# Will this change to a Trainium2 kernel pass its check?

The kernel runs 3 model parts in a row (pythia1b, helium, granmoe) on the 8 cores of one Trainium2 chip. It is written with Tile and Bass and kept as a source tree under src/, which a build step joins into one file. The check builds it, runs it in the instruction-level simulator with the race detector on, and compares the outputs with a reference. The source before the change passes.

## The change

~~~diff
--- a/src/common/exchange.py
+++ b/src/common/exchange.py
@@ -2,11 +2,11 @@
 from concourse.replica_groups import get_dma_mask_from_physical, logical_to_physical_core_id
 from src.common.order import Mark
 from src.common.shapes import CORES, OWN
-NODE_CORES = 128
+NODE_CORES, ALL_ENGINES = 128, 16
 class Port:
     def __init__(self, k, name):
         self.arrived, self.sent = (k.tc.alloc_semaphore(f"{kind}_{name}") for kind in ("arrived", "sent"))
-        self.total, self.to_root = 0, False
+        self.total, self.own = 0, k.pool.remote_dma_broadcast_local_sem_inc
 def _open(k, name, after):
     port = k.ports[name] = Port(k, name)
     k.hold(k.pool, *after)
@@ -28,23 +28,21 @@
                 k.pool.remote_dma(to(rank), source, port.arrived, port.sent, root.pnc, root.rid, mask)
             if rank:
                 k.pool.sem_inc(port.arrived, sum(_engines(r) for r in range(CORES)) * len(transfers))
-        for port, (_, transfers, _) in zip(ports, jobs):
-            k.pool.wait_ge(port.sent, _engines(rank) * len(transfers))
+            if _engines(rank) < ALL_ENGINES:
+                k.pool.sem_inc(port.sent, (ALL_ENGINES - _engines(rank)) * len(transfers))
         assert mask.bit_count() == _engines(rank)
     for port, (name, transfers, _) in zip(ports, jobs):
-        port.total = sum(_engines(r) for r in range(CORES)) * len(transfers)
-        port.to_root = True
+        port.total, port.own = sum(_engines(r) for r in range(CORES)) * len(transfers), ALL_ENGINES * len(transfers)
         k.ports[name] = port
 def all_sent(k):
-    for name, port in k.ports.items():
-        if not port.to_root:
-            k.hold(k.pool, sent(k, name))
+    for name in k.ports:
+        k.hold(k.pool, sent(k, name))
 def _engines(rank):
-    return 16 if rank < CORES // 2 else 8
+    return ALL_ENGINES if rank < CORES // 2 else 8
 def arrival(k, name):
     return Mark(k.ports[name].arrived, k.ports[name].total, None)
 def sent(k, name):
-    return Mark(k.ports[name].sent, k.pool.remote_dma_broadcast_local_sem_inc, None)
+    return Mark(k.ports[name].sent, k.ports[name].own, None)
 def signal(k, name, *after):
     port = _open(k, name, after)
     inst = k.pool.remote_sem_update_broadcast(port.arrived, port.sent)
--- a/src/granmoe/plan.py
+++ b/src/granmoe/plan.py
@@ -6,10 +6,10 @@
     ("k_past", "act", 36864, (ROWS, SEQS, LANES * HEAD), BF16, "front", "up"),
     ("v_stage", "w3", 28672, (ROWS, SEQS, LANES * HEAD), BF16, "gate_up", "gate_up"),
     ("v_past", "w3", 16384, (NEW + 1, LANES, SEQS * HEAD), BF16, "gate_up", "decode"),
-    ("g_wq", "act", 27648, (P, TILES, 2 * HEAD), BF16, "front", "up"),
-    ("g_wk", "act", 29696, (P, TILES, HEAD), BF16, "front", "up"),
-    ("g_wv", "act", 30720, (P, TILES, HEAD), BF16, "front", "up"),
-    ("f_tmp", "act", 31744, (P, 2, TILES * HEAD), F32, "front", "up"),
+    ("g_wq", "act", 49152, (P, TILES, 2 * HEAD), BF16, "front", "attend"),
+    ("g_wk", "act", 51200, (P, TILES, HEAD), BF16, "front", "attend"),
+    ("g_wv", "act", 52224, (P, TILES, HEAD), BF16, "front", "attend"),
+    ("f_tmp", "act", 53248, (P, 2, TILES * HEAD), F32, "front", "attend"),
     ("g_wo", "w2", 28672, (P, 2, 1024), BF16, "gate_up", "final"),
     ("keys_t", "act", 49152, (P, PAIRS, COLUMNS), BF16, "up", "decode"),
     ("f_q", "act", 57984, (P, TILES, 2, 2 * HEAD), BF16, "front", "decode"),
--- a/src/granmoe/prepare.py
+++ b/src/granmoe/prepare.py
@@ -33,8 +33,7 @@
     k.hold(k.pool, k.keys_made)
     k.keys_repeated = k.done("pool", k.pool.tensor_copy(k.a["keys_t"][:, :, PAST:], k.a["keys_t"][:, :, : COLUMNS - PAST]))
 def clear_parts(k):
-    k.hold(k.pool, k.gate_up_done, k.joined[-1], k.now("pool"))
-    k.parts_cleared = k.done("pool", k.pool.memset(k.a["recv_z"], 0.0))
+    k.parts_cleared = k.done("dve", k.dve.memset(k.a["recv_z"], 0.0))
 def sort_values(k, lanes):
     k.hold(k.dve, k.loaded["v_stage"])
     if LANES - 1 in lanes:
@@ -44,23 +43,24 @@
         k.values_made = k.done("dve", k.dve.tensor_copy(k.a["v_past"][:ROWS, lane].rearrange("p (b e) -> p b e", b=SEQS), source))
 def _turned(k, w, out):
     by_cos, by_sin = (k.a["f_tmp"][:, n, :].rearrange("p (d h e) -> p d h e", d=TILES, h=2) for n in range(2))
+    k.hold(k.dve, k.now("dve"))
     for n, product in enumerate((by_cos, by_sin)):
         trig = k.a["g_trig"][:, n, :].unsqueeze(1).unsqueeze(1).broadcast_to([P, TILES, 2, 32])
-        last = k.pool.tensor_tensor(product, w.rearrange("p d (h e) -> p d h e", h=2), trig, ALU.mult)
-    k.settle("pool", last)
+        yield k.done("dve", k.dve.tensor_tensor(product, w.rearrange("p d (h e) -> p d h e", h=2), trig, ALU.mult))
     c, s = by_cos, by_sin
-    k.pool.tensor_tensor(c[:, :, 0, :], c[:, :, 0, :], s[:, :, 1, :], ALU.subtract)
-    k.settle("pool", k.pool.tensor_tensor(c[:, :, 1, :], c[:, :, 1, :], s[:, :, 0, :], ALU.add))
-    k.hold(k.pool, _gained(k, k.a["f_tmp"][:, 0, :].rearrange("p (d m) -> p d m", d=TILES), out))
+    k.hold(k.dve, k.now("dve"))
+    yield k.done("dve", k.dve.tensor_tensor(c[:, :, 0, :], c[:, :, 0, :], s[:, :, 1, :], ALU.subtract))
+    yield k.done("dve", k.dve.tensor_tensor(c[:, :, 1, :], c[:, :, 1, :], s[:, :, 0, :], ALU.add))
+    k.hold(k.dve, k.now("dve"))
+    yield from _gained(k, k.a["f_tmp"][:, 0, :].rearrange("p (d m) -> p d m", d=TILES), out)
 def _gained(k, w, out):
     gain = k.a["gains"][:, GAIN_G : GAIN_G + TILES].unsqueeze(2).broadcast_to([P, TILES, HEAD])
     for copy in range(2):
-        last = k.pool.tensor_tensor(out[:, :, copy * HEAD : (copy + 1) * HEAD], w, gain, ALU.mult)
-    return k.done("pool", last)
+        yield k.done("dve", k.dve.tensor_tensor(out[:, :, copy * HEAD : (copy + 1) * HEAD], w, gain, ALU.mult))
 def fold_weights(k):
-    k.hold(k.pool, k.gains_made, k.loaded["g_wq"], k.loaded["g_wk"], k.loaded["g_wv"])
+    k.hold(k.dve, k.gains_made, k.small["rest"].now(), k.loaded["g_wq"], k.loaded["g_wk"], k.loaded["g_wv"])
     for g in range(2):
-        _turned(k, k.a["g_wq"][:, :, g * HEAD : (g + 1) * HEAD], k.a["f_q"][:, :, g, :])
-    _turned(k, k.a["g_wk"], k.a["f_k"])
-    _gained(k, k.a["g_wv"], k.a["f_v"])
+        yield from _turned(k, k.a["g_wq"][:, :, g * HEAD : (g + 1) * HEAD], k.a["f_q"][:, :, g, :])
+    yield from _turned(k, k.a["g_wk"], k.a["f_k"])
+    yield from _gained(k, k.a["g_wv"], k.a["f_v"])
 
--- a/src/helium/body.py
+++ b/src/helium/body.py
@@ -1,8 +1,9 @@
 from src.common.exchange import arrival, sent
 from src.common.fold import rows_from_tiles
+from src.granmoe import prepare
 from src.helium import down, gate_up, norm
 from src.pythia1b import finish
-FOLD_AT = (4, 5)
+FOLD_AT = (3, 4)
 def gate_and_up(k):
     k.act.preload_act_table_set("natural_log_exp_and_others")
     k.joined, k.squared = [None] * 7, [None, None]
@@ -31,6 +32,7 @@
         k.hold(engine, sent(k, "part_b"))
     banks = {d: 4 + n % 4 for n, d in enumerate(tiles)}
     if 0 in banks:
+        prepare.clear_parts(k)
         for d in (0, 1):
             down.product(k, d, banks[d], range(6))
     for d in tiles:
--- a/src/pythia1b/prompt.py
+++ b/src/pythia1b/prompt.py
@@ -1,5 +1,6 @@
 from src.common import vectors
 from src.common.shapes import P
+from src.granmoe import prepare
 from src.pythia1b import attend, mlp, norm, project, rope, spread
 UP_BANKS = (6, 1, 0, 2, 3, 4, 1, 0)
 def warm(k, count, bank=0):
@@ -64,8 +65,12 @@
     for f in (6, 7):
         mlp.gelu(k, f, 1, UP_BANKS[f], filled[f])
 def down_second_half(k):
+    steps = prepare.fold_weights(k)
     for d in range(16):
         bank = 4 + d % 4
         mlp.keep_part(k, d, "send_b", bank, mlp.down(k, d, 1, bank))
+        if d > 1:
+            for _ in range(1 + d % 2):
+                next(steps, None)
     k.parts_b = (k.now("act"), k.now("dve"))
 
--- a/src/pythia1b/second.py
+++ b/src/pythia1b/second.py
@@ -5,6 +5,7 @@
 BEFORE = 5
 KEY_BANKS = (4, 5, 6, 7)
 def turn_keys(k):
+    k.hold(k.dve, k.now("dve"))
     transposed = [prepare.transpose_keys(k, group, bank) for group, bank in enumerate(KEY_BANKS)]
     for group, bank in enumerate(KEY_BANKS):
         prepare.keep_keys(k, group, bank, transposed[group])
--- a/src/schedule.py
+++ b/src/schedule.py
@@ -18,7 +18,7 @@
         section.finish("w_o w_down", k.down_a_done)
         section.finish("x w_v w_q w_k h_a h_m", k.up_done)
         section.finish("w_gate", k.gate_up_done)
-        section.finish("g_wq g_wk g_wv f_tmp bias_raw", k.now("pool"))
+        section.finish("bias_raw", k.now("pool"))
         k.hold(k.sp, arrival(k, "part_h1"))
         store.rows_landed(k, section, "rows_b", "rows_b")
         store.rows_landed(k, section, "rows_a", "rows_a")
@@ -45,10 +45,8 @@
     prompt.attention_and_up(k)
     k.hold(k.pool, k.softmax_done)
     project.clear(k)
-    prepare.fold_weights(k)
-    exchange.signal(k, "folded", k.now("pool"))
     prompt.down_second_half(k)
-    exchange.scatter_parts(k, "part_b", "send_b", "recv_b", *k.parts_b, arrival(k, "folded"))
+    exchange.scatter_parts(k, "part_b", "send_b", "recv_b", *k.parts_b)
     second.turn_keys(k)
     exchange.signal(k, "turned", k.keys_read)
     prepare.repeat_keys(k)
@@ -66,7 +64,6 @@
     rows_b = exchange.rows_job(k, "rows_b", "piece_b", "rows_b", k.piece_b, arrival(k, "part_a"))
     rows_a = exchange.rows_job(k, "rows_a", "piece_a", "rows_a", k.piece_a)
     exchange.to_root(k, [rows_b, rows_a])
-    prepare.clear_parts(k)
     k.shared = {}
     h_body.down_tiles(k, range(8))
     exchange.gather(k, "x", k.a["send_x"], k.a["recv_x"], *k.shared.values(), arrival(k, "gated"), k.parts_cleared)
~~~

## Review

The change rewrites the sent semaphore count in src/common/exchange.py, moves buffers in src/granmoe/plan.py and drops waits. What do the order and the signals in src/schedule.py look like before the change?

~~~text
$ cat -n src/schedule.py | sed -n '1,80p'
1	from src.common import consts, exchange, store, vectors
2	from src.common.exchange import arrival
3	from src.granmoe import body as g_body
4	from src.granmoe import finish as g_finish
5	from src.granmoe import load as g_load
6	from src.granmoe import prepare, project
7	from src.helium import body as h_body
8	from src.helium import load as h_load
9	from src.pythia1b import finish, load, prompt, second
10	def run(k):
11	    with k.open("constants", ends=("pool",)):
12	        consts.emit(k)
13	        prepare.constants(k)
14	    with k.open("stack") as section:
15	        layer_one(k)
16	        layer_two(k)
17	        layer_three(k)
18	        section.finish("w_o w_down", k.down_a_done)
19	        section.finish("x w_v w_q w_k h_a h_m", k.up_done)
20	        section.finish("w_gate", k.gate_up_done)
21	        section.finish("g_wq g_wk g_wv f_tmp bias_raw", k.now("pool"))
22	        k.hold(k.sp, arrival(k, "part_h1"))
23	        store.rows_landed(k, section, "rows_b", "rows_b")
24	        store.rows_landed(k, section, "rows_a", "rows_a")
25	    store.prompt_rows(k, 1, "rows_b")
26	    store.prompt_rows(k, 0, "rows_a")
27	    with k.open("final") as section:
28	        store.rows_landed(k, section, "rows_h", "rows_h")
29	        g_finish.fold(k, 1)
30	        exchange.all_sent(k)
31	    store.helium_rows(k)
32	    store.decoded(k)
33	def layer_one(k):
34	    vectors.load_gains(k)
35	    k.stream.feed(load.prompt(k))
36	    projections = load.projections(k)
37	    k.stream.feed(projections[:1], k.loaded["x0"])
38	    k.stream.feed(projections[1:2], k.loaded["x1"])
39	    k.stream.feed(projections[2:] + load.up(k))
40	    vectors.load_rest(k)
41	    k.stream.feed(load.out(k) + g_load.projections(k) + g_load.past(k, "k_past", "k_past"))
42	    prompt.front(k)
43	    prompt.projections(k)
44	    k.stream.feed(h_load.gate(k) + h_load.up_low(k), k.k_filled)
45	    prompt.attention_and_up(k)
46	    k.hold(k.pool, k.softmax_done)
47	    project.clear(k)
48	    prepare.fold_weights(k)
49	    exchange.signal(k, "folded", k.now("pool"))
50	    prompt.down_second_half(k)
51	    exchange.scatter_parts(k, "part_b", "send_b", "recv_b", *k.parts_b, arrival(k, "folded"))
52	    second.turn_keys(k)
53	    exchange.signal(k, "turned", k.keys_read)
54	    prepare.repeat_keys(k)
55	    second.up_first_half(k, range(second.BEFORE))
56	    k.folded_b = finish.fold_on_pe(k, 1, "recv_b", "own_b", 4, arrival(k, "part_b"))
57	    exchange.gather(k, "y", exchange.flat(k.a["own_b"]), k.a["recv_y"], *k.folded_b, arrival(k, "turned"))
58	    second.up_first_half(k, range(second.BEFORE, 8))
59	    k.stream.feed(h_load.up_high(k) + h_load.down(k), arrival(k, "y"), exchange.sent(k, "y"), k.up_done)
60	    second.down_first_half(k)
61	    k.stream.feed(g_load.past(k, "v_past", "v_stage") + g_load.output(k), k.down_a_done)
62	    exchange.scatter_parts(k, "part_a", "send_a", "recv_a", *k.parts_a)
63	def layer_two(k):
64	    h_body.gate_and_up(k)
65	    exchange.signal(k, "gated", k.gate_up_done, k.piece_a)
66	    rows_b = exchange.rows_job(k, "rows_b", "piece_b", "rows_b", k.piece_b, arrival(k, "part_a"))
67	    rows_a = exchange.rows_job(k, "rows_a", "piece_a", "rows_a", k.piece_a)
68	    exchange.to_root(k, [rows_b, rows_a])
69	    prepare.clear_parts(k)
70	    k.shared = {}
71	    h_body.down_tiles(k, range(8))
72	    exchange.gather(k, "x", k.a["send_x"], k.a["recv_x"], *k.shared.values(), arrival(k, "gated"), k.parts_cleared)
73	    h_body.down_tiles(k, range(8, 16, 2))
74	    prepare.sort_values(k, (0, 1))
75	    exchange.scatter_lane(k, "part_h0", "send_h", 0, "recv_h0", *k.parts_h)
76	    h_body.down_tiles(k, range(9, 16, 2))
77	    prepare.sort_values(k, (2, 3))
78	    exchange.scatter_lane(k, "part_h1", "send_h", 1, "recv_h1", *k.parts_h)
79	def layer_three(k):
80	    g_body.decode(k)
~~~

The memory plan in src/granmoe/plan.py is edited by the change, with g_wq, g_wk, g_wv and f_tmp moved inside act. Which tensors share those byte ranges, and for which stages do they live?

~~~text
$ cat -n src/granmoe/plan.py | sed -n '1,60p'
1	from src.common.arena import BF16, F32
2	from src.common.shapes import P
3	from src.granmoe.config import COLUMNS, HEAD, LANES, NEW, PADDED, PAIRS, ROWS, SEQS, TILES
4	SMALL = 8192
5	BUFFERS = [
6	    ("k_past", "act", 36864, (ROWS, SEQS, LANES * HEAD), BF16, "front", "up"),
7	    ("v_stage", "w3", 28672, (ROWS, SEQS, LANES * HEAD), BF16, "gate_up", "gate_up"),
8	    ("v_past", "w3", 16384, (NEW + 1, LANES, SEQS * HEAD), BF16, "gate_up", "decode"),
9	    ("g_wq", "act", 27648, (P, TILES, 2 * HEAD), BF16, "front", "up"),
10	    ("g_wk", "act", 29696, (P, TILES, HEAD), BF16, "front", "up"),
11	    ("g_wv", "act", 30720, (P, TILES, HEAD), BF16, "front", "up"),
12	    ("f_tmp", "act", 31744, (P, 2, TILES * HEAD), F32, "front", "up"),
13	    ("g_wo", "w2", 28672, (P, 2, 1024), BF16, "gate_up", "final"),
14	    ("keys_t", "act", 49152, (P, PAIRS, COLUMNS), BF16, "up", "decode"),
15	    ("f_q", "act", 57984, (P, TILES, 2, 2 * HEAD), BF16, "front", "decode"),
16	    ("f_k", "act", 62080, (P, TILES, 2 * HEAD), BF16, "front", "decode"),
17	    ("f_v", "act", 64128, (P, TILES, 2 * HEAD), BF16, "front", "decode"),
18	    ("recv_z", "w1", 45056, (P, 8, 256), BF16, "hdown", "final"),
19	    ("g_trig", "const", 3264, (P, 2, 32), BF16, "front", "final"),
20	    ("parity", "const", 2816, (P, PAIRS, 2, 2), F32, "front", "final"),
21	    ("pick_new", "const", 3008, (NEW + 1, P), BF16, "front", "final"),
22	    ("g_x", "const", 3392, (P, TILES, PADDED), BF16, "up", "decode"),
23	    ("g_sq", "w1", SMALL + 512, (P, TILES, SEQS), BF16, "hdown", "decode"),
24	    ("g_root", "w1", SMALL + 896, (P, SEQS), F32, "hdown", "decode"),
25	    ("g_mask", "w1", SMALL + 992, (P, PAIRS, 2, 2), F32, "hdown", "decode"),
26	    ("g_q", "w1", SMALL + 1184, (P, PAIRS, 2, 2), BF16, "hdown", "decode"),
27	    ("g_ktmp", "w1", SMALL + 1280, (P, PAIRS, 2), F32, "hdown", "decode"),
28	    ("g_v", "w1", SMALL + 1376, (P, SEQS), F32, "hdown", "decode"),
29	    ("g_top", "w1", SMALL + 1472, (P, 2, 48), F32, "hdown", "decode"),
30	    ("g_diff", "w1", SMALL + 1856, (P, LANES, 48), F32, "hdown", "decode"),
31	    ("g_p", "w1", SMALL + 2624, (P, LANES, 48), BF16, "hdown", "decode"),
32	    ("g_tmp", "w1", SMALL + 3008, (P, 3, 48), F32, "hdown", "decode"),
33	    ("g_mix", "const", 3904, (P, 16, 2, 2), BF16, "up", "decode"),
34	    ("g_part", "w1", SMALL + 3584, (P, 256), BF16, "hdown", "decode"),
35	    ("g_rows", "w1", SMALL + 4096, (P, 256), F32, "hdown", "final"),
36	    ("g_out", "w1", SMALL + 5120, (P, 256), BF16, "hdown", "final"),
37	]
~~~

The change alters Port, to_root, all_sent and sent in src/common/exchange.py. Which increments and waits touch the arrived and sent semaphores there before the change?

~~~text
$ cat -n src/common/exchange.py | sed -n '1,80p'
1	from concourse.libnrt import PhysicalAddress
2	from concourse.replica_groups import get_dma_mask_from_physical, logical_to_physical_core_id
3	from src.common.order import Mark
4	from src.common.shapes import CORES, OWN
5	NODE_CORES = 128
6	class Port:
7	    def __init__(self, k, name):
8	        self.arrived, self.sent = (k.tc.alloc_semaphore(f"{kind}_{name}") for kind in ("arrived", "sent"))
9	        self.total, self.to_root = 0, False
10	def _open(k, name, after):
11	    port = k.ports[name] = Port(k, name)
12	    k.hold(k.pool, *after)
13	    return port
14	def _send(k, name, out, in_, after, **pattern):
15	    port = _open(k, name, after)
16	    inst = k.pool.remote_dma_broadcast_einops(out, in_, port.arrived, port.sent, **pattern)
17	    port.total = inst.ins.remote_sem_inc()
18	def to_root(k, jobs):
19	    ports = [Port(k, name) for name, _, _ in jobs]
20	    for arm in k.pool.switch_core_id(n=NODE_CORES):
21	        rank = arm.logical % CORES
22	        root = PhysicalAddress.from_phys(logical_to_physical_core_id(arm.logical - rank))
23	        mask = get_dma_mask_from_physical(arm.pa.phys, root.phys)
24	        for port, (_, transfers, after) in zip(ports, jobs):
25	            for mark in after:
26	                k.pool.wait_ge(mark.sem, mark.value)
27	            for to, source in transfers:
28	                k.pool.remote_dma(to(rank), source, port.arrived, port.sent, root.pnc, root.rid, mask)
29	            if rank:
30	                k.pool.sem_inc(port.arrived, sum(_engines(r) for r in range(CORES)) * len(transfers))
31	        for port, (_, transfers, _) in zip(ports, jobs):
32	            k.pool.wait_ge(port.sent, _engines(rank) * len(transfers))
33	        assert mask.bit_count() == _engines(rank)
34	    for port, (name, transfers, _) in zip(ports, jobs):
35	        port.total = sum(_engines(r) for r in range(CORES)) * len(transfers)
36	        port.to_root = True
37	        k.ports[name] = port
38	def all_sent(k):
39	    for name, port in k.ports.items():
40	        if not port.to_root:
41	            k.hold(k.pool, sent(k, name))
42	def _engines(rank):
43	    return 16 if rank < CORES // 2 else 8
44	def arrival(k, name):
45	    return Mark(k.ports[name].arrived, k.ports[name].total, None)
46	def sent(k, name):
47	    return Mark(k.ports[name].sent, k.pool.remote_dma_broadcast_local_sem_inc, None)
48	def signal(k, name, *after):
49	    port = _open(k, name, after)
50	    inst = k.pool.remote_sem_update_broadcast(port.arrived, port.sent)
51	    port.total = inst.ins.remote_sem_inc()
52	def flat(ap):
53	    return ap.rearrange("p a b -> p (a b)")
54	def scatter_parts(k, name, send, recv, *after):
55	    _send(k, name, k.a[recv], flat(k.a[send]), after, rearrange="R p (S f) -> S p R f")
56	def scatter_lane(k, name, send, lane, recv, *after):
57	    tiles = k.a[send].rearrange("p (i j) t -> p j i t", j=2)[:, lane]
58	    _send(k, name, k.a[recv], tiles, after, rearrange="R p S t -> S p R t")
59	def gather(k, name, mine, every, *after):
60	    _send(k, name, every, mine, after, repeat="R p f -> S p R f")
61	def rows_job(k, name, piece, rows, *after):
62	    def half(n):
63	        return lambda rank: k.a[rows][:, n, rank * OWN : (rank + 1) * OWN]
64	    return name, [(half(n), k.a[piece][:, n, :]) for n in range(2)], after
~~~

The files of src need to be known before the plan, the order and the marks can be followed. Which files does src hold?

~~~text
$ wc -l src/*
    1 src/NAME
  206 src/build.py
   64 src/common/arena.py
   30 src/common/consts.py
   64 src/common/exchange.py
   18 src/common/fold.py
   35 src/common/kit.py
   16 src/common/norms.py
   71 src/common/order.py
   12 src/common/shapes.py
   14 src/common/store.py
   20 src/common/stream.py
   47 src/common/vectors.py
   77 src/granmoe/attend.py
   17 src/granmoe/body.py
   14 src/granmoe/config.py
   22 src/granmoe/finish.py
   14 src/granmoe/load.py
   37 src/granmoe/plan.py
   65 src/granmoe/prepare.py
   53 src/granmoe/project.py
   38 src/helium/body.py
    5 src/helium/config.py
   24 src/helium/down.py
   12 src/helium/finish.py
   32 src/helium/gate_up.py
   18 src/helium/load.py
   24 src/helium/norm.py
   23 src/helium/plan.py
   24 src/main.py
   50 src/pythia1b/attend.py
    8 src/pythia1b/config.py
   47 src/pythia1b/finish.py
   19 src/pythia1b/load.py
   42 src/pythia1b/mlp.py
   27 src/pythia1b/norm.py
   50 src/pythia1b/plan.py
   39 src/pythia1b/project.py
   70 src/pythia1b/prompt.py
   27 src/pythia1b/rope.py
   23 src/pythia1b/second.py
   27 src/pythia1b/spread.py
   82 src/schedule.py
 1608 total
~~~

src/granmoe/plan.py puts keys_t at act 49152, inside which the new g_wq, g_wk, g_wv and f_tmp lie; schedule.py line 51 makes part_b wait for folded. Hazards: shared bytes, recv_b written early, clear_parts without waits, the sent counts. Which other act tensors lie there in src/pythia1b/plan.py?

~~~text
$ cat -n src/pythia1b/plan.py | sed -n '1,50p'
1	from src.common.arena import BF16, F32
2	from src.common.shapes import HALF, OWN, P, T, TILES
3	BUFFERS = [
4	    ("x", "w1", 0, (P, 3, 2048), BF16, "front", "front"),
5	    ("w_v", "w1", 12288, (P, 2, 2048), BF16, "front", "qk"),
6	    ("w_q", "w1", 20480, (P, 2, 2048), BF16, "front", "qk"),
7	    ("w_k", "w1", 28672, (P, 2, 2048), BF16, "front", "qk"),
8	    ("h_a", "w1", 36864, (P, TILES, T), BF16, "front", "qk"),
9	    ("h_m", "w1", 49152, (P, TILES, T), BF16, "front", "up"),
10	    ("w_up", "w2", 0, (P, 2, 8192), BF16, "front", "up"),
11	    ("w_o", "w3", 0, (P, 2, 2048), BF16, "front", "down_a"),
12	    ("w_down", "w3", 8192, (P, 8, 2048), BF16, "front", "down_a"),
13	    ("hid", "act", 0, (P, 8, T), BF16, "attend", "down_a"),
14	    ("q_t", "act", 6144, (P, 2, T), BF16, "qk", "attend"),
15	    ("k_t", "act", 7680, (P, 2, T), BF16, "qk", "attend"),
16	    ("junk", "act", 12288, (P, 2048), BF16, "front", "front"),
17	    ("v_r", "act", 13824, (P, 3, OWN), BF16, "qk", "attend"),
18	    ("probs", "act", 11520, (P, 3, T), BF16, "attend", "attend"),
19	    ("probs_t", "act", 9216, (P, 3, T), BF16, "attend", "attend"),
20	    ("mix_t", "act", 15360, (P, 2, T), BF16, "attend", "down_a"),
21	    ("rope_tab", "act", 16896, (64, 2, T), BF16, "front", "attend"),
22	    ("rope_tmp", "act", 18432, (64, 2, T), F32, "qk", "attend"),
23	    ("send_b", "act", 21504, (P, TILES, HALF), BF16, "down_b", "fold"),
24	    ("recv_b", "act", 27648, (P, 8, 2 * HALF), BF16, "down_b", "fold"),
25	    ("send_a", "act", 6144, (P, TILES, HALF), BF16, "down_a", "gate_up"),
26	    ("recv_a", "act", 33792, (P, 8, 2 * HALF), BF16, "down_b", "gate_up"),
27	    ("own_b", "act", 12288, (P, 2, HALF), BF16, "fold", "hdown"),
28	    ("own_a", "act", 13440, (P, 2, HALF), BF16, "fold", "gate_up"),
29	    ("fold_tmp", "act", 20480, (P, HALF), F32, "fold", "gate_up"),
30	    ("recv_y", "act", 39936, (P, 8, 2 * HALF), BF16, "down_b", "decode"),
31	    ("piece_b", "act", 16896, (96, 2, OWN), BF16, "fold", "gate_up"),
32	    ("piece_a", "act", 17920, (96, 2, OWN), BF16, "fold", "gate_up"),
33	    ("x_own", "act", 66176, (96, 4, OWN), BF16, "front", "gate_up"),
34	    ("rows_b", "w3", 0, (96, 2, 2048), BF16, "fold", "gate_up"),
35	    ("rows_a", "w3", 8192, (96, 2, 2048), BF16, "fold", "gate_up"),
36	    ("gains", "const", 0, (P, 88), F32, "front", "final"),
37	    ("rows_ln", "const", 4096, (8, 1024), BF16, "front", "front"),
38	    ("rows_rms", "const", 6144, (12, OWN), BF16, "front", "front"),
39	    ("bias_raw", "const", 864, (P, 20), BF16, "front", "final"),
40	    ("bias", "const", 928, (P, 20), F32, "front", "final"),
41	    ("stats", "const", 1024, (P, 2, 4, 6), F32, "front", "front"),
42	    ("moments", "const", 1312, (P, 2, 2), F32, "front", "front"),
43	    ("norm_scale", "const", 1344, (P, 3), F32, "front", "front"),
44	    ("act_sums", "const", 1376, (P, 4), F32, "front", "front"),
45	    ("row_max", "const", 1408, (P, 3, 2), F32, "front", "attend"),
46	    ("row_sum", "const", 1440, (P, 3, 2), F32, "front", "attend"),
47	    ("trig_raw", "const", 1472, (P, 3, 2, 32), BF16, "front", "front"),
48	]
49	GAIN_A, BIAS_A, GAIN_M, BIAS_M, GAIN_H, GAIN_G = 0, 16, 32, 48, 64, 80
50	B_Q, B_K, B_V, B_UP, B_O, B_DOWN, B_OUT = 0, 2, 4, 6, 14, 16, 18
~~~

The pythia plan puts recv_b at act 27648 and recv_a at 33792, where the old g_wq and f_tmp lay. Whether another tenant is there is not yet shown in full. Which tensors does src/helium/plan.py place in act, and what lies near recv_z at w1 45056?

~~~text
$ cat -n src/helium/plan.py | sed -n '1,23p'
1	from src.common.arena import BF16, F32
2	from src.common.shapes import HALF, OWN, P, TILES
3	from src.helium.config import HIDDEN
4	BUFFERS = [
5	    ("w_gate", "w1", 0, (P, 8, 2 * HIDDEN), BF16, "attend", "gate_up"),
6	    ("h_up_lo", "w1", 28160, (P, 5, 2 * HIDDEN), BF16, "attend", "gate_up"),
7	    ("h_up_hi", "w1", 49152, (P, 3, 2 * HIDDEN), BF16, "down_a", "gate_up"),
8	    ("h_down", "w2", 0, (P, 7, 2048), BF16, "down_a", "hdown"),
9	    ("h_sq", "act", 21504, (P, 8, 2, HALF), BF16, "gate_up", "gate_up"),
10	    ("h_in", "act", 27648, (P, TILES, HALF), BF16, "gate_up", "gate_up"),
11	    ("h_hid", "act", 0, (P, 7, HALF), BF16, "gate_up", "hdown"),
12	    ("h_root", "act", 2688, (P, HALF), F32, "gate_up", "gate_up"),
13	    ("h_tmp0", "act", 3456, (P, 2, HALF), F32, "gate_up", "gate_up"),
14	    ("h_tmp1", "act", 68224, (P, 2, HALF), F32, "gate_up", "gate_up"),
15	    ("send_h", "act", 21504, (P, TILES, HALF), BF16, "hdown", "decode"),
16	    ("send_x", "act", 69760, (P, 192), BF16, "hdown", "decode"),
17	    ("recv_h0", "act", 27648, (P, 8, HALF), BF16, "hdown", "decode"),
18	    ("recv_h1", "act", 30720, (P, 8, HALF), BF16, "hdown", "decode"),
19	    ("recv_x", "act", 33792, (P, 8, 192), BF16, "hdown", "decode"),
20	    ("own_h", "act", 6144, (P, 2, HALF), BF16, "hdown", "decode"),
21	    ("piece_h", "act", 6912, (96, 2, OWN), BF16, "hdown", "decode"),
22	    ("rows_h", "w1", 0, (96, 2, 2048), BF16, "hdown", "final"),
23	]
~~~

The pythia plan gave the offsets of recv_b and recv_a, and the buffers carry stage names. How does src/common/arena.py turn region, offset, first stage and last stage into tiles, and does it order or check overlapping ones?

~~~text
$ cat -n src/common/arena.py | sed -n '1,64p'
1	import math
2	from contextlib import contextmanager
3	from concourse import mybir
4	BF16, F32 = mybir.dt.bfloat16, mybir.dt.float32
5	WIDTH = {BF16: 2, F32: 4}
6	PHASES = ("front", "qk", "attend", "up", "down_b", "down_a", "fold", "gate_up", "hdown", "decode", "final")
7	ZONES = {"const": (0, 7168), "w1": (7168, 61440), "w2": (68608, 32768), "w3": (101376, 40960), "act": (142336, 70400)}
8	TOTAL = 212736
9	BANKS = 8
10	class Buffer:
11	    def __init__(self, name, zone, offset, shape, dtype, first, last):
12	        self.name, self.shape, self.dtype = name, shape, dtype
13	        self.bytes = math.prod(shape[1:]) * WIDTH[dtype]
14	        self.start = ZONES[zone][0] + offset
15	        self.span = range(PHASES.index(first), PHASES.index(last) + 1)
16	        assert offset % 32 == 0 and offset + self.bytes <= ZONES[zone][1], f"{name}: does not fit its zone"
17	    def clashes(self, other):
18	        bytes_meet = self.start < other.start + other.bytes and other.start < self.start + self.bytes
19	        return bytes_meet and self.span.start < other.span.stop and other.span.start < self.span.stop
20	class Arena:
21	    def __init__(self, nc, base, banks, plans):
22	        self.nc, self.base, self.bank = nc, base, banks
23	        self.buffers = {}
24	        for plan in plans:
25	            for row in plan:
26	                new = Buffer(*row)
27	                assert new.name not in self.buffers, f"{new.name}: placed twice"
28	                for old in self.buffers.values():
29	                    assert not new.clashes(old), f"{new.name} and {old.name} share bytes in one phase"
30	                self.buffers[new.name] = new
31	        self.tensors, self.touched = {}, set()
32	    def __getitem__(self, name):
33	        self.touched.add(name)
34	        return self.whole(name)
35	    def whole(self, name):
36	        if name.startswith("bank"):
37	            return self.bank[int(name[4:])][:, :]
38	        if name not in self.tensors:
39	            b = self.buffers[name]
40	            self.tensors[name] = self.nc.alloc_sbuf_tensor_at(name, list(b.shape), b.dtype, offset=self.base + b.start)
41	        return self.tensors[name][tuple(slice(None) for _ in self.buffers[name].shape)]
42	    def f32(self, bank, parts, *dims):
43	        self.touched.add(f"bank{bank}")
44	        flat = self.bank[bank][:parts, : math.prod(dims)]
45	        return _shaped(flat, dims)
46	    def bf16(self, bank, parts, *dims):
47	        self.touched.add(f"bank{bank}")
48	        n = math.prod(dims)
49	        flat = self.bank[bank][:parts, : (n + 1) // 2].bitcast(BF16)
50	        return _shaped(flat[:, :n], dims)
51	def _shaped(flat, dims):
52	    if len(dims) == 1:
53	        return flat
54	    names = "abcd"[: len(dims)]
55	    pattern = f"p ({' '.join(names)}) -> p {' '.join(names)}"
56	    return flat.rearrange(pattern, **dict(zip(names[1:], dims[1:])))
57	@contextmanager
58	def open_arena(nc, plans):
59	    from contextlib import ExitStack
60	    with ExitStack() as stack:
61	        base = -(-nc.sbuf_base // 32) * 32
62	        stack.enter_context(nc.sbuf_tensor("arena_slab", [128, TOTAL // 4], F32))
63	        banks = [stack.enter_context(nc.psum_tensor(f"bank{b}", [128, 512], F32)) for b in range(BANKS)]
64	        yield Arena(nc, base, banks, plans)
~~~

The pythia plan does not show the code that fills keys_t and folds the weights. What do the old transpose_keys, keep_keys, clear_parts and fold_weights wait for in src/granmoe/prepare.py?

~~~text
$ cat -n src/granmoe/prepare.py | sed -n '1,65p'
1	from src.common.consts import diagonal
2	from src.common.kit import ALU
3	from src.common.shapes import P
4	from src.granmoe.config import COLUMNS, HEAD, LANES, NEW, PAST, ROWS, SEQS, TILES
5	from src.pythia1b.plan import GAIN_G
6	GROUP = 3
7	def constants(k):
8	    parity, pick = k.a["parity"], k.a["pick_new"]
9	    k.settle("pool", k.pool.memset(parity, 0.0))
10	    k.settle("pool", k.pool.memset(parity[0:64, :, 0, :], 1.0))
11	    k.settle("pool", k.pool.memset(parity[64:128, :, 1, :], 1.0))
12	    k.settle("pool", k.pool.memset(pick, 0.0))
13	    k.settle("pool", diagonal(k, pick, NEW, 1.0, step=0))
14	def transpose_keys(k, group, bank):
15	    k.bank(bank)
16	    k.hold(k.pe, k.loaded["k_past"])
17	    out = k.a.bf16(bank, P, GROUP, LANES, ROWS)
18	    for g in range(GROUP):
19	        for lane in range(LANES):
20	            for parity in range(2):
21	                b = 2 * (group * GROUP + g) + parity
22	                keys = k.a["k_past"][:, b, HEAD * lane : HEAD * (lane + 1)]
23	                half = out[HEAD * parity : HEAD * (parity + 1), g, lane, :]
24	                last = k.pe.transpose(half, keys, k.a["ident"][:ROWS, :ROWS])
25	    k.keys_read = k.done("pe", last)
26	    return k.keys_read
27	def keep_keys(k, group, bank, transposed):
28	    k.hold(k.dve, transposed)
29	    pairs = k.a["keys_t"][:, group * GROUP : (group + 1) * GROUP, :PAST]
30	    k.keys_made = k.done("dve", k.dve.tensor_copy(pairs, k.a.bf16(bank, P, GROUP, PAST)))
31	    k.release(bank, k.keys_made)
32	def repeat_keys(k):
33	    k.hold(k.pool, k.keys_made)
34	    k.keys_repeated = k.done("pool", k.pool.tensor_copy(k.a["keys_t"][:, :, PAST:], k.a["keys_t"][:, :, : COLUMNS - PAST]))
35	def clear_parts(k):
36	    k.hold(k.pool, k.gate_up_done, k.joined[-1], k.now("pool"))
37	    k.parts_cleared = k.done("pool", k.pool.memset(k.a["recv_z"], 0.0))
38	def sort_values(k, lanes):
39	    k.hold(k.dve, k.loaded["v_stage"])
40	    if LANES - 1 in lanes:
41	        k.settle("dve", k.dve.memset(k.a["v_past"][64 : NEW + 1, LANES - 1, :], 0.0))
42	    for lane in lanes:
43	        source = k.a["v_stage"].rearrange("p b (l e) -> p l b e", l=LANES)[:, lane]
44	        k.values_made = k.done("dve", k.dve.tensor_copy(k.a["v_past"][:ROWS, lane].rearrange("p (b e) -> p b e", b=SEQS), source))
45	def _turned(k, w, out):
46	    by_cos, by_sin = (k.a["f_tmp"][:, n, :].rearrange("p (d h e) -> p d h e", d=TILES, h=2) for n in range(2))
47	    for n, product in enumerate((by_cos, by_sin)):
48	        trig = k.a["g_trig"][:, n, :].unsqueeze(1).unsqueeze(1).broadcast_to([P, TILES, 2, 32])
49	        last = k.pool.tensor_tensor(product, w.rearrange("p d (h e) -> p d h e", h=2), trig, ALU.mult)
50	    k.settle("pool", last)
51	    c, s = by_cos, by_sin
52	    k.pool.tensor_tensor(c[:, :, 0, :], c[:, :, 0, :], s[:, :, 1, :], ALU.subtract)
53	    k.settle("pool", k.pool.tensor_tensor(c[:, :, 1, :], c[:, :, 1, :], s[:, :, 0, :], ALU.add))
54	    k.hold(k.pool, _gained(k, k.a["f_tmp"][:, 0, :].rearrange("p (d m) -> p d m", d=TILES), out))
55	def _gained(k, w, out):
56	    gain = k.a["gains"][:, GAIN_G : GAIN_G + TILES].unsqueeze(2).broadcast_to([P, TILES, HEAD])
57	    for copy in range(2):
58	        last = k.pool.tensor_tensor(out[:, :, copy * HEAD : (copy + 1) * HEAD], w, gain, ALU.mult)
59	    return k.done("pool", last)
60	def fold_weights(k):
61	    k.hold(k.pool, k.gains_made, k.loaded["g_wq"], k.loaded["g_wk"], k.loaded["g_wv"])
62	    for g in range(2):
63	        _turned(k, k.a["g_wq"][:, :, g * HEAD : (g + 1) * HEAD], k.a["f_q"][:, :, g, :])
64	    _turned(k, k.a["g_wk"], k.a["f_k"])
65	    _gained(k, k.a["g_wv"], k.a["f_v"])
~~~

keys_t starts in phase up while the moved buffers end in attend; h_up_lo and recv_z share w1 bytes from 45056 if HIDDEN is large. Which marks stand before the moved clear_parts in helium down_tiles?

~~~text
$ cat -n src/helium/body.py | sed -n '1,38p'
1	from src.common.exchange import arrival, sent
2	from src.common.fold import rows_from_tiles
3	from src.helium import down, gate_up, norm
4	from src.pythia1b import finish
5	FOLD_AT = (4, 5)
6	def gate_and_up(k):
7	    k.act.preload_act_table_set("natural_log_exp_and_others")
8	    k.joined, k.squared = [None] * 7, [None, None]
9	    k.hold(k.act, arrival(k, "y"), sent(k, "part_b"))
10	    k.h_in_ready += [norm.scale_input(k, d) for d in range(4, 16)]
11	    for half in range(2):
12	        norm.squares(k, half)
13	    for f in range(7):
14	        banks = (2 * (f % 2), 2 * (f % 2) + 1)
15	        gated, upped = gate_up.product(k, "w_gate", f, banks[0]), gate_up.product(k, "h_up", f, banks[1])
16	        if f == 0:
17	            norm.root(k, 3)
18	            k.act.preload_act_table_set("silu_and_others")
19	        gate_up.join(k, f, banks, gated, upped)
20	        if f == 1:
21	            k.piece_b = rows_from_tiles(k, "own_b", "piece_b", 6, *k.folded_b)
22	        if f == FOLD_AT[0]:
23	            opened = finish.residual(k, 0, 4)
24	            k.hold(k.dve, arrival(k, "part_a"))
25	        if f in FOLD_AT:
26	            folded = finish.fold_lane(k, FOLD_AT.index(f), "recv_a", "own_a", 4, opened)
27	    k.piece_a = rows_from_tiles(k, "own_a", "piece_a", 4, folded)
28	    k.gate_up_done = k.now("pe")
29	def down_tiles(k, tiles):
30	    for engine in (k.act, k.dve):
31	        k.hold(engine, sent(k, "part_b"))
32	    banks = {d: 4 + n % 4 for n, d in enumerate(tiles)}
33	    if 0 in banks:
34	        for d in (0, 1):
35	            down.product(k, d, banks[d], range(6))
36	    for d in tiles:
37	        down.keep_part(k, d, banks[d], down.product(k, d, banks[d], range(6, 7) if d < 2 else range(7)))
38	    k.parts_h = (k.now("act"), k.now("dve"))
~~~

The arena result leaves open which engine computes the gate and up products and reads h_up_lo last. On which engine does src/helium/gate_up.py run the products, and where does it set joined?

~~~text
$ cat -n src/helium/gate_up.py | sed -n '1,32p'
1	from src.common.kit import ACT, ALU
2	from src.common.shapes import HALF, TILES, by_tile
3	from src.helium.config import tile_rows
4	def tile_of(k, name, d):
5	    block = d // 2
6	    if name == "w_gate":
7	        return by_tile(k.a[name])[:, d, :], k.loaded[f"w_gate{block // 2}"]
8	    if block < 5:
9	        return by_tile(k.a["h_up_lo"])[:, d, :], k.loaded[f"h_up_lo{int(block > 1)}"]
10	    return by_tile(k.a["h_up_hi"])[:, d - 10, :], k.loaded["h_up_hi0"]
11	def product(k, name, f, bank):
12	    rows = tile_rows(f)
13	    k.bank(bank)
14	    out = k.a.f32(bank, rows, HALF)
15	    for d in range(TILES):
16	        w, loaded = tile_of(k, name, d)
17	        k.hold(k.pe, k.h_in_ready[d], loaded)
18	        last = k.pe.matmul(out, w[:, 128 * f : 128 * f + rows], k.a["h_in"][:, d, :], start=d == 0, stop=d == TILES - 1)
19	    return k.done("pe", last)
20	def join(k, f, banks, gated, upped):
21	    rows, slot = tile_rows(f), f % 2
22	    tmp, root = k.a[f"h_tmp{slot}"][:rows], k.a["h_root"][:rows]
23	    k.hold(k.dve, gated, k.root_ready, k.joined[f - 2] if f > 1 else None)
24	    scaled = k.done("dve", k.dve.tensor_tensor(tmp[:, 0, :], k.a.f32(banks[0], rows, HALF), root, ALU.mult))
25	    k.release(banks[0], scaled)
26	    k.hold(k.act, scaled)
27	    silu = k.done("act", k.act.activation(tmp[:, 0, :], tmp[:, 0, :], ACT.Silu))
28	    k.hold(k.dve, upped)
29	    scaled = k.done("dve", k.dve.tensor_tensor(tmp[:, 1, :], k.a.f32(banks[1], rows, HALF), root, ALU.mult))
30	    k.release(banks[1], scaled)
31	    k.hold(k.dve, silu, scaled)
32	    k.joined[f] = k.done("dve", k.dve.tensor_tensor(k.a["h_hid"][:rows, f, :], tmp[:, 0, :], tmp[:, 1, :], ALU.mult))
~~~

prepare.py showed the old fold marked its outputs on pool. The new one marks dve, so readers of f_q, f_k and f_v need another wait. Which waits stand before their reads in src/granmoe/project.py?

~~~text
$ cat -n src/granmoe/project.py | sed -n '1,53p'
1	from src.common.exchange import arrival
2	from src.common.kit import ALU
3	from src.common.norms import inverse_root
4	from src.common.shapes import CORES, P
5	from src.granmoe.config import PAIRS, PAST, SEQS, TILES, WIDTH
6	def by_group(ap):
7	    return ap.rearrange("p g (r a) -> p r a g", a=2)
8	def clear(k):
9	    k.pool.memset(k.a["g_x"], 0.0)
10	    k.cleared = k.settle("pool", k.pool.memset(k.a["g_mix"], 0.0))
11	def inputs(k, bank):
12	    k.bank(bank)
13	    out = k.a.f32(bank, P, TILES * SEQS)
14	    tiles = k.a["recv_y"].rearrange("p i (j t) -> p i j t", j=2)[:, 0:4, :, 168:192]
15	    k.pe.matmul(out.rearrange("p (i j t) -> p i j t", i=4, j=2), k.a["ident"], tiles, start=True, stop=False)
16	    k.hold(k.pe, arrival(k, "x"))
17	    for r in range(CORES):
18	        last = k.pe.matmul(out, k.a["ident"], k.a["recv_x"][:, r, :], start=False, stop=r == CORES - 1)
19	    x = k.a["g_x"][:, :, :SEQS]
20	    k.hold(k.dve, k.done("pe", last), k.cleared)
21	    k.x_ready = k.done("dve", k.dve.tensor_copy(x, out.rearrange("p (d t) -> p d t", t=SEQS)))
22	    k.release(bank, k.x_ready)
23	    k.hold(k.dve, k.x_ready)
24	    return k.done("dve", k.dve.tensor_tensor(k.a["g_sq"], x, x, ALU.mult))
25	def root(k, bank, squared):
26	    k.bank(bank)
27	    k.hold(k.pe, squared)
28	    out = k.a.f32(bank, P, SEQS)
29	    for d in range(TILES):
30	        last = k.pe.matmul(out, k.a["ones"], k.a["g_sq"][:, d, :], start=d == 0, stop=d == TILES - 1)
31	    k.hold(k.act, k.done("pe", last))
32	    rooted = inverse_root(k, k.a["g_root"], out, WIDTH, k.a["eps"])
33	    k.release(bank, rooted)
34	    k.hold(k.dve, rooted)
35	    root = k.a["g_root"].rearrange("p (r a) -> p r a", a=2).unsqueeze(3).broadcast_to([P, PAIRS, 2, 2])
36	    k.settle("dve", k.dve.tensor_tensor(k.a["g_mask"], k.a["parity"], root, ALU.mult))
37	def products(k, bank):
38	    k.bank(bank)
39	    k.hold(k.pe, k.x_ready)
40	    out = k.a.f32(bank, P, 4, SEQS)
41	    for slot, w in enumerate((k.a["f_q"][:, :, 0, :], k.a["f_q"][:, :, 1, :], k.a["f_k"], k.a["f_v"])):
42	        for d in range(TILES):
43	            last = k.pe.matmul(out[:, slot, :], w[:, d, :], k.a["g_x"][:, d, :SEQS], start=d == 0, stop=d == TILES - 1)
44	    return k.done("pe", last)
45	def keep(k, bank, projected):
46	    out, mask = k.a.f32(bank, P, 4, SEQS), k.a["g_mask"]
47	    k.hold(k.dve, projected)
48	    k.q_ready = k.done("dve", k.dve.tensor_tensor(k.a["g_q"], by_group(out[:, 0:2, :]), mask, ALU.mult))
49	    k.hold(k.dve, k.keys_repeated)
50	    key = out[:, 2, :].rearrange("p (r a) -> p r a", a=2)
51	    k.settle("dve", k.dve.tensor_tensor(k.a["g_ktmp"], key, mask[:, :, :, 0], ALU.mult))
52	    k.key_ready = k.done("dve", k.dve.tensor_tensor(k.a["keys_t"][:, :, PAST], k.a["g_ktmp"][:, :, 0], k.a["g_ktmp"][:, :, 1], ALU.add))
53	    k.release(bank, k.done("dve", k.dve.tensor_tensor(k.a["g_v"], out[:, 3, :], k.a["g_root"], ALU.mult)))
~~~

Joined holds upped before its multiply on dve, so the moved memset follows the last gate and up products there. x_ready covers the fold on dve for f_q, f_k, f_v. Open: sent mixes remote DMA and pool increments. The diff drops to_root's wait for its sends and leaves that wait to all_sent. Who else in src uses recv_z, parts_cleared, to_root, sent, all_sent, piece, rows_job or fold_weights?

~~~text
$ grep -rnE 'recv_z|parts_cleared|to_root|sent\(|piece_|rows_job|folded|fold_weights|k\.ports' src
src/schedule.py:30:        exchange.all_sent(k)
src/schedule.py:48:    prepare.fold_weights(k)
src/schedule.py:49:    exchange.signal(k, "folded", k.now("pool"))
src/schedule.py:51:    exchange.scatter_parts(k, "part_b", "send_b", "recv_b", *k.parts_b, arrival(k, "folded"))
src/schedule.py:56:    k.folded_b = finish.fold_on_pe(k, 1, "recv_b", "own_b", 4, arrival(k, "part_b"))
src/schedule.py:57:    exchange.gather(k, "y", exchange.flat(k.a["own_b"]), k.a["recv_y"], *k.folded_b, arrival(k, "turned"))
src/schedule.py:59:    k.stream.feed(h_load.up_high(k) + h_load.down(k), arrival(k, "y"), exchange.sent(k, "y"), k.up_done)
src/schedule.py:65:    exchange.signal(k, "gated", k.gate_up_done, k.piece_a)
src/schedule.py:66:    rows_b = exchange.rows_job(k, "rows_b", "piece_b", "rows_b", k.piece_b, arrival(k, "part_a"))
src/schedule.py:67:    rows_a = exchange.rows_job(k, "rows_a", "piece_a", "rows_a", k.piece_a)
src/schedule.py:68:    exchange.to_root(k, [rows_b, rows_a])
src/schedule.py:72:    exchange.gather(k, "x", k.a["send_x"], k.a["recv_x"], *k.shared.values(), arrival(k, "gated"), k.parts_cleared)
src/schedule.py:81:    z = ("z", [(lambda rank: k.a["recv_z"][:, rank, :], k.a["g_part"])], (k.part_z,))
src/schedule.py:82:    exchange.to_root(k, [z, exchange.rows_job(k, "rows_h", "piece_h", "rows_h", k.piece_h)])
src/common/exchange.py:9:        self.total, self.to_root = 0, False
src/common/exchange.py:11:    port = k.ports[name] = Port(k, name)
src/common/exchange.py:18:def to_root(k, jobs):
src/common/exchange.py:36:        port.to_root = True
src/common/exchange.py:37:        k.ports[name] = port
src/common/exchange.py:38:def all_sent(k):
src/common/exchange.py:39:    for name, port in k.ports.items():
src/common/exchange.py:40:        if not port.to_root:
src/common/exchange.py:41:            k.hold(k.pool, sent(k, name))
src/common/exchange.py:45:    return Mark(k.ports[name].arrived, k.ports[name].total, None)
src/common/exchange.py:46:def sent(k, name):
src/common/exchange.py:47:    return Mark(k.ports[name].sent, k.pool.remote_dma_broadcast_local_sem_inc, None)
src/common/exchange.py:61:def rows_job(k, name, piece, rows, *after):
src/pythia1b/plan.py:31:    ("piece_b", "act", 16896, (96, 2, OWN), BF16, "fold", "gate_up"),
src/pythia1b/plan.py:32:    ("piece_a", "act", 17920, (96, 2, OWN), BF16, "fold", "gate_up"),
src/granmoe/body.py:11:    k.hold(k.dve, sent(k, "part_a"))
src/granmoe/body.py:15:    folded = h_finish.fold(k, 1, 5)
src/granmoe/body.py:16:    k.piece_h = rows_from_tiles(k, "own_h", "piece_h", 6, folded)
src/granmoe/plan.py:18:    ("recv_z", "w1", 45056, (P, 8, 256), BF16, "hdown", "final"),
src/granmoe/finish.py:20:        last = k.pe.matmul(out, k.a["ident"], k.a["recv_z"][:, r, :], start=r == 0, stop=r == CORES - 1)
src/granmoe/prepare.py:37:    k.parts_cleared = k.done("pool", k.pool.memset(k.a["recv_z"], 0.0))
src/granmoe/prepare.py:60:def fold_weights(k):
src/helium/body.py:9:    k.hold(k.act, arrival(k, "y"), sent(k, "part_b"))
src/helium/body.py:21:            k.piece_b = rows_from_tiles(k, "own_b", "piece_b", 6, *k.folded_b)
src/helium/body.py:26:            folded = finish.fold_lane(k, FOLD_AT.index(f), "recv_a", "own_a", 4, opened)
src/helium/body.py:27:    k.piece_a = rows_from_tiles(k, "own_a", "piece_a", 4, folded)
(42 lines in all)
~~~

The grep of src gave one reader of recv_z, at line 20 of src/granmoe/finish.py. Source lines showed to_root serves z and rows_h too, with g_part as source. Mixed increments on sent stay open in the library. Does the changed kernel pass the check?

## Verdict

1. The fold moves from pool to dve, its buffers to act 49152 and up; the folded signal goes, clear_parts moves to dve, and sent waits leave to_root.
2. recv_b (act 27648) lay on g_wq, so folded guarded it. The three plans place no other tensor on its bytes before down_b. The signal turned still guards recv_y over k_past.
3. keys_t now overlies g_wq and f_tmp. Fold and keep_keys both run on dve, and the new hold in turn_keys orders them. _turned yields 6 steps three times, _gained 2: 20 steps. Tiles 2 to 15 call next 7 + 14 = 21 times, so the fold finishes first.
4. Project.products holds x_ready, a later dve count, before reading f_q, f_k and f_v.
5. recv_z may share bytes with h_up_lo. Dve held upped of the last join (gate_up.py line 28) before the memset; the x gather holds parts_cleared.
6. fold_lane at f == 3 still follows the part_a wait, which pool sent before layer_two.
7. piece_a, piece_b, piece_h and g_part have no later tenant in the plans, so late sends read intact bytes. The sent count is 16 per transfer: engines plus the pool addition; the wait asks for the full total, so no increment can replace another.
8. Weightiest and partly open: library treatment of mixed increments. It likely passes.

Forecast: passes.

## The check

~~~text
tile_stack_pythia1b_helium_granmoe.py: 41 modules, 1447 lines
Relative error of output 0 in the simulator: 4.123e-03
Relative error of output 1 in the simulator: 4.886e-03
Relative error of output 2 in the simulator: 4.886e-03
1 passed
~~~

## What the pass rests on

The check printed 1 passed with relative errors of 4.123e-03, 4.886e-03 and 4.886e-03, so the answer holds. The folded signal is gone, and its safety rests on recv_b having no other live tenant. Does putting g_wv back at act 30720, inside recv_b, fail without that signal?

Moving g_wq, g_wk, g_wv and f_tmp off the bytes of recv_b, act 27648 to 33792, is what allows the folded signal to go. recv_b occupies those bytes, and other cores write it as soon as their own part_b scatter starts. With g_wv back at 30720, a core's dve may still read it in the last fold steps while another core's part_b lands there. Nothing then orders that remote write behind the local read, so the race detector should report a data race, or the buffer check a read of recv_b's bytes.

~~~diff
--- a/src/granmoe/plan.py
+++ b/src/granmoe/plan.py
@@ -8,7 +8,7 @@
     ("v_past", "w3", 16384, (NEW + 1, LANES, SEQS * HEAD), BF16, "gate_up", "decode"),
     ("g_wq", "act", 49152, (P, TILES, 2 * HEAD), BF16, "front", "attend"),
     ("g_wk", "act", 51200, (P, TILES, HEAD), BF16, "front", "attend"),
-    ("g_wv", "act", 52224, (P, TILES, HEAD), BF16, "front", "attend"),
+    ("g_wv", "act", 30720, (P, TILES, HEAD), BF16, "front", "attend"),
     ("f_tmp", "act", 53248, (P, 2, TILES * HEAD), F32, "front", "attend"),
     ("g_wo", "w2", 28672, (P, 2, 1024), BF16, "gate_up", "final"),
     ("keys_t", "act", 49152, (P, PAIRS, COLUMNS), BF16, "up", "decode"),
~~~

The build should pass, and the run should stop with a RaceCondition between a remote part_b write to recv_b and the dve read of g_wv on a receiving core, which is a data race.

~~~text
tile_stack_pythia1b_helium_granmoe.py: 41 modules, 1447 lines
E   concourse.bass_interp.WorkerRaceCondition: Worker process crashed during simulation: 1 (exit code 1), 2 (exit code 1), 3 (exit code 1), 4 (exit code 1), 5 (exit code 1), 6 (exit code 1), 7 (exit code 1), 8 (exit code 1)
E   Worker 1 raised bass_rust.RaceCondition: Multi-core race on timed_kernel/recv_b_1143: prior op issued by core 0, current op issued by core 4 (detected on core 0)
E   WRITE(timed_kernel/recv_b_1143) without proper synchronization with prior op READ(timed_kernel/g_wv_199) which is core 0 DVE instruction #80, but this WRITE is only synchronized with core 0 DVE instructions through #0.
E   Prior Instruction I-1142 : DVE TensorTensor out=[dt.bfloat16@timed_kernel/f_v_1127_set+64:[[1024, 128], [128, 8], [1, 64]]] in=[dt.bfloat16@timed_kernel/g_wv_199_set:[[512, 128], [1, 512]], dt.float32@timed_kernel/gains_319_set+80:[[88, 128], [1, 8], [0, 64]]] op=AluOpType.mult  update:S[count_dve]++1 layer=timed_kernel
E   Current Instruction I-1146 :  PL RemoteDMABroadcastHostgenTriggerAnt out=[dt.bfloat16@timed_kernel/recv_b_1143_set:[[3072, 128], [1, 3072]]] in=[dt.bfloat16@timed_kernel/send_b_912_set:[[3072, 128], [1, 3072]]] contiguous_bytes=768 remote_sem=116 remote_sem_name=arrived_part_b local_sem_update=SyncUpdate(sync_type='semaphore', id=117, ant_name='sent_part_b', update_mode='sem-add-imm', update_value=16, update_reg=None) src_stride_d=768 src_stride_i=262144 src_stride_j=0 dst_stride_s=768 dst_stride_i=262144 dst_stride_j=0 dim_i=128 dim_j=1 dst_shared=False cce=0 cce_dtype=0 replica_group_size=8 port_peer_only=False  layer=timed_kernel
E   Prior READ AP: PhysicalAccessPattern(ap=[[512, 128], [1, 512]], offset=0, dtype=dt.bfloat16, dynamic_ap_info=None, memref='timed_kernel/g_wv_199', memsetref='timed_kernel/g_wv_199_set', shape_register=None, bass_ap=None)
E   Current WRITE AP: PhysicalAccessPattern(ap=[[3072, 128], [1, 384]], offset=1536, dtype=dt.bfloat16, dynamic_ap_info=None, memref='timed_kernel/recv_b_1143', memsetref='timed_kernel/recv_b_1143_set', shape_register=None, bass_ap=None)
E   Shadow view of prior READ:941
E   Shadow view of current WRITE:1127
E   Prior Instruction Traceback:
E     File "test_sim_stack_pythia1b_helium_granmoe.py", line 1161, in test_tile_stack_pythia1b_helium_granmoe
E       _rtest()
E     File "test_sim_stack_pythia1b_helium_granmoe.py", line 867, in test_tile_stack_pythia1b_helium_granmoe
E       _ret = tile_stack_pythia1b_helium_granmoe_kernel(tc, ins, outs)
E     File "src/main.py:24, in tile_stack_pythia1b_helium_granmoe_kernel
E       schedule__run(k)
E     File "src/schedule.py:15, in schedule__run
E       schedule__layer_one(k)
E     File "src/schedule.py:48, in schedule__layer_one
E       pythia1b_prompt__down_second_half(k)
E     File "src/pythia1b/prompt.py:74, in pythia1b_prompt__down_second_half
E       next(steps, None)
E     File "src/granmoe/prepare.py:65, in granmoe_prepare__fold_weights
E       yield from granmoe_prepare___gained(k, k.a["g_wv"], k.a["f_v"])
E     File "src/granmoe/prepare.py:59, in granmoe_prepare___gained
E       yield k.done("dve", k.dve.tensor_tensor(out[:, :, copy * granmoe_config__HEAD : (copy + 1) * granmoe_config__HEAD], w, gain, common_kit__ALU.mult))
E   Current Instruction Traceback:
E     File "test_sim_stack_pythia1b_helium_granmoe.py", line 1161, in test_tile_stack_pythia1b_helium_granmoe
E       _rtest()
E     File "test_sim_stack_pythia1b_helium_granmoe.py", line 867, in test_tile_stack_pythia1b_helium_granmoe
E       _ret = tile_stack_pythia1b_helium_granmoe_kernel(tc, ins, outs)
E     File "src/main.py:24, in tile_stack_pythia1b_helium_granmoe_kernel
E       schedule__run(k)
E     File "src/schedule.py:15, in schedule__run
E       schedule__layer_one(k)
E     File "src/schedule.py:49, in schedule__layer_one
E       common_exchange__scatter_parts(k, "part_b", "send_b", "recv_b", *k.parts_b)
E     File "src/common/exchange.py:53, in common_exchange__scatter_parts
E       common_exchange___send(k, name, k.a[recv], common_exchange__flat(k.a[send]), after, rearrange="R p (S f) -> S p R f")
E     File "src/common/exchange.py:16, in common_exchange___send
E       inst = k.pool.remote_dma_broadcast_einops(out, in_, port.arrived, port.sent, **pattern)
E     File "concourse/bass.py", line 830, in remote_dma_broadcast_einops
E   (The other workers' errors are in this exception's `raised`, and on stderr.)
1 failed
~~~

## Why

The change drops the folded signal, which made each core's part_b scatter wait for the folds of the other cores. In src/granmoe/plan.py it also moves g_wq, g_wk, g_wv and f_tmp, which all shared bytes with recv_b, to act 49152 and up. The changed kernel passed. With g_wv alone put back at 30720, the run stopped with a RaceCondition: the part_b write issued by core 4 into recv_b on core 0 was not ordered behind the dve read of g_wv there. The runs do not isolate the dve hold in turn_keys, the clearing of recv_z on dve or the new sent counts. In these runs, the local fold reads held against other cores' part_b writes with the folded signal, or with their tensors off recv_b's bytes, and the read of g_wv failed with neither.

Read before the verdict: src/schedule.py:1-80, src/granmoe/plan.py:1-60, src/common/exchange.py:1-80, src/pythia1b/plan.py:1-50, src/helium/plan.py:1-23, src/common/arena.py:1-64, src/granmoe/prepare.py:1-65, src/helium/body.py:1-38, src/helium/gate_up.py:1-32, src/granmoe/project.py:1-53.
